# Will this change to a Trainium2 kernel pass its check?

The kernel runs 3 model parts in a row (whispd, granmoe, helium) on the 8 cores of one Trainium2 chip. It is written with Tile and Bass and kept as a source tree under src/, which a build step joins into one file. The check builds it, runs it in the instruction-level simulator with the race detector on, and compares the outputs with a reference. The source before the change passes.

## The change

~~~diff
--- a/src/common/consts.py
+++ b/src/common/consts.py
@@ -25,8 +25,6 @@
         fill = 1.0 if op == NE else HIDDEN
         pool.affine_select(out=out, in_=out, compare_op=op, fill=fill, base=0, pattern=[[-sign, n]], channel_multiplier=sign).then_inc(k.sem("consts.pool"), 1)
 def below_keys(k, lo, hi):
-    if lo == hi:
-        return
     k.dve.memset(k.t.keys_c[64:128, lo:hi], 1.0).then_inc(k.sem("consts.below"), hi - lo)
 def emit_folds(k):
     t, dve, d = k.t, k.dve, k.sem("consts.dve")
--- a/src/schedule.py
+++ b/src/schedule.py
@@ -50,22 +50,22 @@
     norms.first_gains(k)
     qkv.seed(k)
     biases.keys(k)
-    warm.spin(k, 12, bank=3)
     norms.turn_in(k)
+    cross_kv.product_keys(k, 0, index)
+    cross_kv.keys_copied(k, 0)
+    consts.below_keys(k, 3, 6)
+    cross_kv.product_values(k, 0, index)
+    cross_kv.values_copied(k, 0)
     qkv.queries(k, index)
     qkv.keys(k, index)
-    cross_kv.product_keys(k, 0, index)
-    cross_kv.product_values(k, 0, index)
-    cross_kv.values_copied(k, 0)
+    qkv.values(k, index)
     self_attn.scores(k)
     self_attn.maxima(k)
-    cross_kv.keys_copied(k, 0)
-    qkv.values(k, index)
-    self_attn.rows(k)
     cross_kv.turned(k, 1, index)
     cross_kv.lifted(k, 1)
+    consts.below_keys(k, 6, 12)
+    self_attn.rows(k)
     biases.values(k)
-    consts.below_keys(k, 3, 6)
     self_attn.shift(k)
     self_attn.mix(k)
     cross_kv.product_keys(k, 1, index)
@@ -84,7 +84,6 @@
             cross_kv.keys_copied(k, i)
         cross_kv.product_values(k, i, index)
         cross_kv.values_copied(k, i)
-        consts.below_keys(k, *((6, 8), (8, 10), (10, 12), (12, 12), (12, 12))[i - 1])
         if i == 2:
             out_proj.seed_x(k, index)
         if i % 2:
--- a/src/whispd/loads.py
+++ b/src/whispd/loads.py
@@ -30,10 +30,10 @@
     return [
         Load("x", k.t.x[0:96], k.ins["whispd_x"].rearrange("(p r) d -> r p d", p=2)),
         mem[0],
+        *_rows(k, "wck", "w_ck"),
+        *_rows(k, "wcv", "w_cv"),
         *_rows(k, "wq", "w_q"),
         *_rows(k, "wk", "w_k"),
-        *_rows(k, "wck", "w_ck"),
-        *_rows(k, "wcv", "w_cv"),
         *_rows(k, "wv", "w_v"),
         mem[1],
         mem[2],
~~~

## Review

The change reorders src/schedule.py, drops a warm spin, moves below_keys and reorders the loads. What does the unchanged schedule emit, in which order, and around which lines do the moved calls stand?

~~~text
$ cat -n src/schedule.py | sed -n '1,80p'
1	from src import pace
2	from src.common import consts, exchange, stream, tables, vectors, warm
3	from src.common.order import wait
4	from src.granmoe import combine, experts, fold
5	from src.granmoe import loads as granmoe_loads
6	from src.granmoe import tokens as granmoe_tokens
7	from src.helium import attend, cache, output
8	from src.helium import loads as helium_loads
9	from src.helium import qkv as helium_qkv
10	from src.helium import tokens as helium_tokens
11	from src.whispd import biases, cross_attn, cross_kv, cross_q, handover, loads, mlp, norms, out_proj, qkv, self_attn
12	NORM = 28
13	def emit(k):
14	    every = loads.weights(k) + granmoe_loads.weights(k) + helium_loads.weights(k)
15	    pace.set(every)
16	    index = {load.name: i for i, load in enumerate(every)}
17	    enter(k, every)
18	    whispd(k, index)
19	    granmoe(k, index)
20	    helium(k, index)
21	    settle(k)
22	def enter(k, every):
23	    stream.issue(k, every, 0, 1)
24	    vectors.fetch(k, k.sp, "gain", loads.group(k, "gain"))
25	    stream.issue(k, every, 1)
26	    tables.logs(k)
27	    k.locate()
28	    vectors.fetch(k, k.pool, "keys", loads.group(k, "keys"))
29	    consts.emit(k)
30	    consts.below_keys(k, 0, 3)
31	    vectors.fetch(k, k.pool, "values", loads.group(k, "values"))
32	    vectors.fetch(k, k.pool, "out", loads.below_x(k))
33	    exchange.meet(k)
34	    for name in ("cross", "mlp"):
35	        vectors.fetch(k, k.pool, name, loads.group(k, name))
36	    vectors.fetch(k, k.pool, "granmoe", granmoe_loads.vectors(k))
37	    vectors.fetch(k, k.pool, "helium", helium_loads.vectors(k))
38	def whispd(k, index):
39	    self_attention(k, index)
40	    cross_attention(k, index)
41	    feed_forward(k, index)
42	def self_attention(k, index):
43	    t = k.t
44	    wait(k, k.pe, ("consts.pool", 1), ("consts.dve", 2))
45	    warm.spin(k, 30, bank=3)
46	    norms.statistics(k, index)
47	    norms.normalize(k)
48	    cross_kv.turned(k, 0, index)
49	    cross_kv.lifted(k, 0)
50	    norms.first_gains(k)
51	    qkv.seed(k)
52	    biases.keys(k)
53	    warm.spin(k, 12, bank=3)
54	    norms.turn_in(k)
55	    qkv.queries(k, index)
56	    qkv.keys(k, index)
57	    cross_kv.product_keys(k, 0, index)
58	    cross_kv.product_values(k, 0, index)
59	    cross_kv.values_copied(k, 0)
60	    self_attn.scores(k)
61	    self_attn.maxima(k)
62	    cross_kv.keys_copied(k, 0)
63	    qkv.values(k, index)
64	    self_attn.rows(k)
65	    cross_kv.turned(k, 1, index)
66	    cross_kv.lifted(k, 1)
67	    biases.values(k)
68	    consts.below_keys(k, 3, 6)
69	    self_attn.shift(k)
70	    self_attn.mix(k)
71	    cross_kv.product_keys(k, 1, index)
72	    self_attn.turned(k)
73	    cross_kv.keys_copied(k, 1)
74	    out_proj.gather(k, "heads", t.mix_t, t.mix_all, ("self.dve", 7))
75	    source_tiles(k, index)
76	    out_proj.project(k, "heads", index, "wo", t.mix_all)
77	def source_tiles(k, index):
78	    for i in range(1, 6):
79	        if i < 5:
80	            cross_kv.turned(k, i + 1, index)
~~~

Lines 42 to 80 show the unchanged order: keys_copied 0 stands after self_attn.maxima, and below_keys (3, 6) follows biases.values. The first part of the schedule places the second below_keys at line 68 and the first at line 30. Which lines of src/ define, increment or wait for consts.below, and which ones touch keys_c?

~~~text
$ grep -rnE 'below|keys_c\b' src
src/schedule.py:30:    consts.below_keys(k, 0, 3)
src/schedule.py:32:    vectors.fetch(k, k.pool, "out", loads.below_x(k))
src/schedule.py:68:    consts.below_keys(k, 3, 6)
src/schedule.py:87:        consts.below_keys(k, *((6, 8), (8, 10), (10, 12), (12, 12), (12, 12))[i - 1])
src/common/consts.py:27:def below_keys(k, lo, hi):
src/common/consts.py:30:    k.dve.memset(k.t.keys_c[64:128, lo:hi], 1.0).then_inc(k.sem("consts.below"), hi - lo)
src/whispd/cross_attn.py:17:        wait(k, k.pe, *(((("cq.act", 2), ("kv.keys", 8), ("consts.below", 12)), (("kv.keys", 12),), ())[j]))
src/whispd/cross_attn.py:22:    chain(k.pe, bank[0:ROWS, :].rearrange("q (i r) -> q i r", i=4), [(t.queries_c[:, h, :], t.keys_c[:, 4 * j : 4 * j + 4, h, :])], opens=True).then_inc(k.sem("cross.s"), 1)
src/whispd/cross_attn.py:43:        last = k.pe.matmul(bank[:, i * 96 : i * 96 + 96], lhsT=t.keys_c[:, 4 * j + i, h, :], rhs=t.queries_c[:, h, :], start=i == 0, stop=True, skip_group_check=True)
src/whispd/cross_kv.py:41:    biases.keys_out(k, k.t.keys_c[0:E, i], k.ps[KEYS[i]], 0, 128, k.sem("kv.keys"))
src/whispd/cross_kv.py:51:        (flat(t.keys_c[0:E, OWN + lo : OWN + hi]), flat(t.keys_c[0:E, lo:hi])),
src/whispd/plan.py:43:    ("keys_c", [128, 12, 3, 128], BF16),
src/whispd/plan.py:54:OVER_KEYS, _ = lay("state", AT["keys_c"], [
src/whispd/plan.py:58:OWN, OVER_END = lay("state", AT["keys_c"] + 7680, [("own", [24, 768], BF16)])
src/whispd/loads.py:20:def below_x(k):
src/granmoe/plan.py:18:assert LOW_END <= before.AT["keys_c"]
src/granmoe/plan.py:19:HIGH, HIGH_END = lay("state", before.AT["keys_c"], [
src/granmoe/plan.py:24:assert HIGH_END <= before.AT["keys_c"] + 7680
src/helium/plan.py:53:assert LOW_END <= whispd.AT["keys_c"]
~~~

The grep showed that cross_attn.py line 17 waits for consts.below at 12. The diff names cross_kv for four of the moved calls. Which engines, banks and semaphores do turned, lifted, product_keys, keys_copied, product_values and values_copied use, and what does each wait for?

~~~text
$ cat -n src/whispd/cross_kv.py | sed -n '1,53p'
1	from src.common import exchange
2	from src.common.matmul import chain
3	from src.common.order import wait
4	from src.common.stream import need
5	from src.common.transpose import turn
6	from src.whispd import biases
7	from src.whispd.config import E, HEADS, WIDE
8	from src.whispd.qkv import pair_and_third
9	OWN = 6
10	PIECES = ((0, 2), (2, 4), (4, 6))
11	KEYS = (6, 0, 6, 5, 6, 5)
12	VALUES = (0, 2, 3, 2, 3, 2)
13	def values(t, i):
14	    return t.values_c[:, i, 0 : HEADS * WIDE].rearrange("p (h e) -> p h e", h=HEADS)
15	def turned(k, i, index):
16	    t = k.t
17	    need(k, k.pe, index, f"mem.{(0, 1, 1, 3, 3, 3)[i]}")
18	    wait(k, k.pe, ("kv.mem_t", i))
19	    turn(k.pe, [(k.pb[7][:, c * 128 : c * 128 + 128], t.mem[:, i, c:768:6]) for c in range(6)], t.ident).then_inc(k.sem("kv.turned"), 1)
20	def lifted(k, i):
21	    t = k.t
22	    wait(k, k.act, ("kv.turned", i + 1), ("kv.pv", max(i - 1, 0)))
23	    k.act.copy(out=t.mem_t[:, i % 2], in_=k.pb[7][:, 0:768].rearrange("p (c r) -> p c r", c=6)).then_inc(k.sem("kv.mem_t"), 1)
24	def product_keys(k, i, index):
25	    t, ps, mem_t = k.t, k.ps[KEYS[i]], k.t.mem_t[:, i % 2]
26	    if i == 0:
27	        need(k, k.pe, index, "wck.0")
28	        wait(k, k.pe, ("bias.dve", 2))
29	    wait(k, k.pe, ("kv.keys", max(2 * i - 2, 0)), ("kv.mem_t", i + 1))
30	    for n, (out, cols) in enumerate(pair_and_third(ps, 128)):
31	        last = chain(k.pe, out, [(t.wck[:, c, cols], mem_t[:, c, :]) for c in range(6)], opens=n == 0)
32	    last.then_inc(k.sem("kv.pk"), 1)
33	def product_values(k, i, index):
34	    t, mem_t = k.t, k.t.mem_t[:, i % 2]
35	    if i == 0:
36	        need(k, k.pe, index, "wcv.0")
37	    wait(k, k.pe, ("kv.vals", max(i - 1, 0)), ("kv.mem_t", i + 1))
38	    chain(k.pe, k.ps[VALUES[i]][:, 0:192], [(mem_t[:, c, :], t.wcv[:, c, :]) for c in range(6)], opens=True).then_inc(k.sem("kv.pv"), 1)
39	def keys_copied(k, i):
40	    wait(k, k.dve, ("kv.pk", i + 1), ("bias.dve", 2))
41	    biases.keys_out(k, k.t.keys_c[0:E, i], k.ps[KEYS[i]], 0, 128, k.sem("kv.keys"))
42	def values_copied(k, i):
43	    wait(k, k.act, ("kv.pv", i + 1))
44	    by_head = k.ps[VALUES[i]][:, 0:192].rearrange("r (h e) -> r h e", h=HEADS)
45	    k.act.copy(out=values(k.t, i)[:, :, 0:E], in_=by_head).then_inc(k.sem("kv.vals"), 1)
46	def piece(k, n):
47	    t, (lo, hi) = k.t, PIECES[n]
48	    wait(k, k.pool, ("kv.keys", 2 * hi), ("kv.vals", hi))
49	    flat = lambda ap: ap.rearrange("p i h e -> p (i h e)")
50	    exchange.across_halves(k, f"kv.in{n}", [
51	        (flat(t.keys_c[0:E, OWN + lo : OWN + hi]), flat(t.keys_c[0:E, lo:hi])),
52	        tuple(t.values_c[:, a + lo : a + hi].rearrange("p i w -> p (i w)") for a in (OWN, 0)),
53	    ])
~~~

Which tiles, banks and semaphores do scores, maxima, rows, shift, mix and turned of self_attn.py use, and what does each wait for?

~~~text
$ cat -n src/whispd/self_attn.py | sed -n '1,66p'
1	from src.common import softmax
2	from src.common.kinds import ds
3	from src.common.matmul import chain
4	from src.common.order import wait
5	from src.common.transpose import turn
6	from src.whispd.config import E, HEADS, ROWS, SCALE, WIDE
7	SHIFTED = (4, 2)
8	def scores(k):
9	    t, ps, pe = k.t, k.ps, k.pe
10	    ident = t.ident[0:ROWS, 0:ROWS]
11	    wait(k, pe, ("consts.pool", 3), ("consts.dve", 3), ("qkv.act", 2), ("qkv.dve", 2))
12	    for bank, heads in ((4, (0, 1)), (2, (2,))):
13	        n = len(heads)
14	        wide = t.mask[:, ds(k.at.pe_mask, 192)].rearrange("q (o r) -> q o r", o=1).broadcast_to([ROWS, n, 192])
15	        chain(pe, ps[bank][0:ROWS, 0 : n * 192].rearrange("q (h r) -> q h r", h=n), [(ident, wide)], opens=True)
16	        for i, h in enumerate(heads):
17	            last = chain(pe, ps[bank][0:ROWS, i * 192 : i * 192 + 192], [(t.queries[:, h, :], t.keys[:, h, :])])
18	        last.then_inc(k.sem("self.pe"), 1)
19	def maxima(k):
20	    t, ps = k.t, k.ps
21	    done, dve = k.sem("self.pe"), k.sem("self.dve")
22	    k.dve.wait_ge(done, 1)
23	    softmax.negated_max(k.dve, t.neg[:, 0:2], ps[4][0:ROWS, 0:384].rearrange("q (h r) -> q h r", h=2)).then_inc(dve, 1)
24	    k.dve.wait_ge(done, 2)
25	    softmax.negated_max(k.dve, t.neg[:, 2:3], ps[2][0:ROWS, 0:192]).then_inc(dve, 1)
26	def rows(k):
27	    t, ps, pe = k.t, k.ps, k.pe
28	    done = k.sem("self.pe")
29	    wait(k, pe, ("self.dve", 2))
30	    for h in range(HEADS):
31	        last = softmax.max_row(pe, ps[5][E : E + 1, h * 96 : h * 96 + 96], t.neg[:, h : h + 1], t.ident)
32	    last.then_inc(done, 1)
33	    k.act.wait_ge(done, 3)
34	    k.act.copy(out=t.queries[E : E + 1], in_=ps[5][E : E + 1, 0:288].rearrange("e (h q) -> e h q", h=3)).then_inc(k.sem("self.act"), 1)
35	def shift(k):
36	    t, ps, pe = k.t, k.ps, k.pe
37	    done = k.sem("self.pe")
38	    strip = t.mask_t[:].rearrange("r j q -> r (j q)")
39	    for j, bank in enumerate(SHIFTED):
40	        hidden = strip[:, ds(k.at.pe_mask + 96 * j, 96)].rearrange("r (o q) -> r o q", o=1).broadcast_to([ROWS, HEADS, 96])
41	        chain(pe, ps[bank][0:ROWS, 0:288].rearrange("r (h q) -> r h q", h=3), [(t.ident[0:ROWS, 0:ROWS], hidden)], opens=True)
42	    wait(k, pe, ("self.act", 1))
43	    for j, bank in enumerate(SHIFTED):
44	        for h in range(HEADS):
45	            last = chain(pe, ps[bank][0:ROWS, h * 96 : h * 96 + 96], [(t.keys[:, h, j * 96 : j * 96 + 96], t.queries[:, h, :])])
46	        last.then_inc(done, 1)
47	        k.act.wait_ge(done, 4 + j)
48	        softmax.weights(k.act, t.probs[:, j, :], ps[bank][0:ROWS, 0:288], SCALE).then_inc(k.sem("self.act"), 1)
49	def mix(k):
50	    t, ps, pe = k.t, k.ps, k.pe
51	    done = k.sem("self.pe")
52	    wait(k, pe, ("qkv.act", 3))
53	    for j in range(2):
54	        wait(k, pe, ("self.act", 2 + j))
55	        for h in range(HEADS):
56	            last = chain(pe, ps[5][0:ROWS, h * WIDE : h * WIDE + WIDE], [(t.probs[:, j, h * 96 : h * 96 + 96], t.values[:, j, h, :])], opens=j == 0 and h == 0)
57	    last.then_inc(done, 1)
58	    wait(k, k.dve, ("self.pe", 6), ("bias.dve", 3))
59	    mixed = ps[5][0:ROWS, 0 : HEADS * WIDE].rearrange("q (h e) -> q h e", h=HEADS)
60	    softmax.divide(k.dve, t.mixed[:].rearrange("q (h e) -> q h e", h=HEADS), mixed, t.inverse[:], k.sem("self.dve"), 2, t.v_bias[0:ROWS, 1, :])
61	def turned(k):
62	    t, done = k.t, k.sem("self.pe")
63	    wait(k, k.pe, ("self.dve", 6))
64	    turn(k.pe, [(k.pb[4][0:32, j * 96 : j * 96 + 96], t.mixed[:, j:192:6]) for j in range(6)], t.ident).then_inc(done, 1)
65	    k.dve.wait_ge(done, 7)
66	    k.dve.tensor_copy(out=t.mix_t[:], in_=k.pb[4][0:32, 0:576]).then_inc(k.sem("self.dve"), 1)
~~~

The change moves qkv.queries and qkv.keys behind the block 0 cross products, and qkv.values ahead of self_attn.scores. Which engines, banks and counts do seed, queries, keys and values in qkv.py use?

~~~text
$ cat -n src/whispd/qkv.py | sed -n '1,42p'
1	from src.common.kinds import ds
2	from src.common.matmul import chain, row
3	from src.common.order import wait
4	from src.common.prenorm import ORDER, ready
5	from src.common.stream import need
6	from src.whispd import biases
7	from src.whispd.config import B_Q, E, ROWS
8	def pair_and_third(bank, n):
9	    return ((bank[:, 0:n], slice(0, 2 * E)), (bank[0:E, n : 2 * n], slice(2 * E, 3 * E)))
10	def seed(k):
11	    wait(k, k.pe, ("vec.keys", 48))
12	    for i, (out, cols) in enumerate(pair_and_third(k.ps[4], ROWS)):
13	        row(k.pe, out, k.t.rows[0:1, B_Q + cols.start : B_Q + cols.stop], k.t.ones[0:1, 0:ROWS], opens=i == 0)
14	def queries(k, index):
15	    t, act, bank = k.t, k.sem("qkv.act"), k.ps[4]
16	    need(k, k.pe, index, "wq.0")
17	    mine = ds(k.at.pe_rows, ROWS)
18	    for out, cols in pair_and_third(bank, ROWS):
19	        for c in ORDER:
20	            if cols.start == 0:
21	                ready(k, k.pe, "ln_a", c)
22	            last = chain(k.pe, out, [(t.wq[:, c, cols], t.h_t[:, c, mine])])
23	    last.then_inc(k.sem("qkv.pe"), 1)
24	    k.act.wait_ge(k.sem("qkv.pe"), 1)
25	    k.act.copy(out=t.queries[0:E, 0:3:2, :], in_=bank[0:E, 0 : 2 * ROWS].rearrange("e (h q) -> e h q", h=2)).then_inc(act, 1)
26	    k.act.copy(out=t.queries[0:E, 1, :], in_=bank[E : 2 * E, 0:ROWS]).then_inc(act, 1)
27	def keys(k, index):
28	    t, pe = k.t, k.pe
29	    need(k, pe, index, "wk.0")
30	    for i, (out, cols) in enumerate(pair_and_third(k.ps[2], 2 * ROWS)):
31	        last = chain(pe, out, [(t.wk[:, c, cols], t.h_t[:, c, :]) for c in range(6)], opens=i == 0)
32	    last.then_inc(k.sem("qkv.pe"), 1)
33	    wait(k, k.dve, ("qkv.pe", 2), ("bias.dve", 2))
34	    biases.keys_out(k, t.keys[0:E], k.ps[2], 1, 2 * ROWS, k.sem("qkv.dve"))
35	def values(k, index):
36	    t, pe, bank = k.t, k.pe, k.ps[3]
37	    need(k, pe, index, "wv.0")
38	    for j in range(2):
39	        last = chain(pe, bank[0:ROWS, j * 192 : j * 192 + 192], [(t.h_t[:, c, j * 96 : j * 96 + 96], t.wv[:, c, :]) for c in range(6)], opens=j == 0)
40	    last.then_inc(k.sem("qkv.pe"), 1)
41	    k.act.wait_ge(k.sem("qkv.pe"), 3)
42	    k.act.copy(out=t.values[:, :, :, 0:E], in_=bank[0:ROWS, 0:384].rearrange("r (j h e) -> r j h e", j=2, h=3)).then_inc(k.sem("qkv.act"), 1)
~~~

The change moves the w_ck and w_cv rows ahead of w_q and w_k in loads.py. Which destinations, pieces and groups does this file give the loads?

~~~text
$ cat -n src/whispd/loads.py | sed -n '1,45p'
1	from src.common.stream import Load
2	from src.common.vectors import as_row, by_partition
3	from src.whispd import config as c
4	GAINS = {"g_a": c.GAIN_A, "b_a": c.BIAS_A, "g_c": c.GAIN_C, "b_c": c.BIAS_C, "g_m": c.GAIN_M, "b_m": c.BIAS_M}
5	ROWS = {"b_q": c.B_Q, "b_k": c.B_K, "b_v": c.B_V, "b_ck": c.B_CK, "b_cv": c.B_CV, "b_cq": c.B_CQ, "b_co": c.B_CO, "b_up": c.B_UP, "b_down": c.B_DOWN}
6	def vector(k, name):
7	    src = k.ins["whispd_" + name]
8	    if name in GAINS:
9	        return k.t.gains_in[:, GAINS[name] : GAINS[name] + 6], by_partition(src[:], 6)
10	    return k.t.rows[0:1, ROWS[name] : ROWS[name] + src.shape[0]], as_row(src[:])
11	GROUPS = {
12	    "gain": ("g_a", "b_a"),
13	    "keys": ("b_q", "b_ck", "b_k"),
14	    "values": ("b_cv", "b_v"),
15	    "cross": ("g_c", "b_c", "b_cq"),
16	    "mlp": ("b_co", "g_m", "b_m", "b_up", "b_down"),
17	}
18	def group(k, name):
19	    return [vector(k, v) for v in GROUPS[name]]
20	def below_x(k):
21	    return [(k.t.x[96:97, i, :], as_row(k.ins["whispd_b_o"][:])) for i in range(2)]
22	def _rows(k, dst, name, pieces=1):
23	    w, src, n = getattr(k.t, dst), k.ins["whispd_" + name].rearrange("(p c) n -> p c n", c=6), 6 // pieces
24	    return [Load(f"{dst}.{i}", w[:, n * i : n * i + n, :], src[:, n * i : n * i + n, :]) for i in range(pieces)]
25	def weights(k):
26	    mem = k.ins["whispd_mem"].rearrange("(p i) d -> p i d", p=128)
27	    mem = [Load(f"mem.{a}", k.t.mem[:, a:b, :], mem[:, a:b, :]) for a, b in ((0, 1), (1, 3), (3, 6))]
28	    down = k.ins["whispd_w_down"].rearrange("(m p) n -> p m n", p=128)
29	    down = [Load(f"wdown.{m}", k.t.wdown[:, m, :], down[:, m, :]) for m in range(6)]
30	    return [
31	        Load("x", k.t.x[0:96], k.ins["whispd_x"].rearrange("(p r) d -> r p d", p=2)),
32	        mem[0],
33	        *_rows(k, "wq", "w_q"),
34	        *_rows(k, "wk", "w_k"),
35	        *_rows(k, "wck", "w_ck"),
36	        *_rows(k, "wcv", "w_cv"),
37	        *_rows(k, "wv", "w_v"),
38	        mem[1],
39	        mem[2],
40	        *_rows(k, "wo", "w_o", 6),
41	        *_rows(k, "wcq", "w_cq"),
42	        *_rows(k, "wco", "w_co", 6),
43	        *_rows(k, "wup", "w_up", 6),
44	        *down,
45	    ]
~~~

biases.keys and biases.values surround the moved calls. Which tiles and waits do they and keys_out have, and on which engines?

~~~text
$ cat -n src/whispd/biases.py | sed -n '1,29p'
1	from src.common.kinds import ADD
2	from src.common.matmul import row
3	from src.common.order import wait
4	from src.whispd.config import B_CK, B_CV, B_K, B_V, E
5	def keys(k):
6	    t, dve, bank = k.t, k.dve, k.ps[6]
7	    for n, first in enumerate((B_CK, B_K)):
8	        for h in range(3):
9	            at, column = E if h == 1 else 0, 3 * n + h
10	            last = row(k.pe, bank[at : at + E, column : column + 1], t.rows[0:1, first + h * E : first + h * E + E], t.ones[0:1, 0:1], opens=column < 2)
11	    last.then_inc(k.sem("bias.pe"), 1)
12	    wait(k, dve, ("bias.pe", 1))
13	    by_head = bank[:, 0:6].rearrange("e (n h) -> e n h", n=2)
14	    for some, heads in ((slice(0, E), slice(0, 3, 2)), (slice(E, 2 * E), slice(1, 2))):
15	        dve.tensor_copy(out=t.k_bias[some, :, heads], in_=by_head[some, :, heads]).then_inc(k.sem("bias.dve"), 1)
16	def values(k):
17	    t, bank = k.t, k.ps[1]
18	    wait(k, k.pe, ("vec.values", 32))
19	    for n, first in enumerate((B_CV, B_V)):
20	        last = row(k.pe, bank[:, 192 * n : 192 * n + 192], t.ones[0:1, 0:128], t.rows[0:1, first : first + 192], opens=n == 0)
21	    last.then_inc(k.sem("bias.pe"), 1)
22	    wait(k, k.dve, ("bias.pe", 2))
23	    k.dve.tensor_copy(out=t.v_bias[:].rearrange("p n v -> p (n v)"), in_=bank[:, 0:384]).then_inc(k.sem("bias.dve"), 1)
24	def keys_out(k, out, bank, n, width, sem):
25	    t, dve = k.t, k.dve
26	    both = bank[0:E, 0 : 2 * width].rearrange("e (h r) -> e h r", h=2)
27	    wide = t.k_bias[0:E, n, 0:3:2].rearrange("e (h o) -> e h o", o=1).broadcast_to([E, 2, width])
28	    dve.tensor_tensor(out=out[:, 0:3:2, :], in0=both, in1=wide, op=ADD).then_inc(sem, 1)
29	    dve.tensor_scalar(out=out[:, 1, :], in0=bank[E : 2 * E, 0:width], scalar1=t.k_bias[E : 2 * E, n, 1:2], scalar2=None, op0=ADD).then_inc(sem, 1)
~~~

product_keys 0 follows norms.turn_in directly now, and the spin that stood before turn_in is gone. Which tiles, banks and counts do statistics, normalize, first_gains and turn_in use in norms.py?

~~~text
$ cat -n src/whispd/norms.py | sed -n '1,34p'
1	from src.common import prenorm
2	from src.common.order import wait
3	from src.common.stream import need
4	from src.whispd import config as c
5	from src.whispd.out_proj import residual
6	def _of(k, first):
7	    return k.t.gains[:, first : first + 6]
8	def _tiles(k):
9	    return [[(k.t.x[0:96, i, lo : lo + 384], lo, []) for lo in (0, 384)] for i in range(2)]
10	def statistics(k, index):
11	    need(k, k.dve, index, "x")
12	    prenorm.statistics(k, "ln_a", _tiles(k))
13	def normalize(k):
14	    prenorm.normalize(k, "ln_a", _tiles(k))
15	def first_gains(k):
16	    t = k.t
17	    k.dve.wait_ge(k.sem("vec.gain"), 32)
18	    k.dve.tensor_copy(out=t.gains[:, 0:12], in_=t.gains_in[:, 0:12]).then_inc(k.sem("gains.dve"), 1)
19	def turn_in(k):
20	    t = k.t
21	    k.dve.wait_ge(k.sem("gains.dve"), 1)
22	    k.act.wait_ge(k.sem("gains.dve"), 1)
23	    ready = [[("ln_a.dve", 8 + 2 * i), ("consts.pool", 1)] for i in range(2)]
24	    prenorm.transposed(k, "ln_a", 2, _of(k, c.GAIN_A), _of(k, c.BIAS_A), 2, t.h_t, ready)
25	def other_gains(k):
26	    wait(k, k.dve, ("vec.cross", 48), ("vec.mlp", 80))
27	    k.dve.tensor_copy(out=k.t.gains[:, 12:36], in_=k.t.gains_in[:, 12:36]).then_inc(k.sem("gains.dve"), 1)
28	    k.dve.wait_ge(k.sem("gains.dve"), 2)
29	    k.act.wait_ge(k.sem("gains.dve"), 2)
30	def before_cross(k):
31	    wait(k, k.pe, ("kv.vals", 6))
32	    prenorm.residual(k, "ln_c", residual(k, "heads"), _of(k, c.GAIN_C), _of(k, c.BIAS_C), 2, k.t.h_t[:, :, 0:96])
33	def before_mlp(k):
34	    prenorm.residual(k, "ln_m", residual(k, "heads2"), _of(k, c.GAIN_M), _of(k, c.BIAS_M), 2, k.t.h_t[:, :, 0:96])
~~~

The change reorders the list of loads whose index the products take. How does stream.py issue the loads, and how does it turn an index into a wait?

~~~text
$ cat -n src/common/stream.py | sed -n '1,18p'
1	RING = 8
2	class Load:
3	    def __init__(self, name, dst, src, after=(), ahead=RING):
4	        self.name, self.dst, self.src, self.after, self.ahead = name, dst, src, after, ahead
5	def slot(k, i):
6	    return k.sem(f"stream.{i % RING}")
7	def complete(k, engine, i):
8	    engine.wait_ge(slot(k, i), 16 * (i // RING + 1))
9	def issue(k, loads, first=0, end=None):
10	    for i, load in list(enumerate(loads))[first:end]:
11	        for name, count in load.after:
12	            k.sp.wait_ge(k.sem(name), count)
13	        for before in sorted({i - load.ahead, i - RING}):
14	            if before >= 0:
15	                complete(k, k.sp, before)
16	        k.sp.dma_start(out=load.dst, in_=load.src).then_inc(slot(k, i), 16)
17	def need(k, engine, index, name):
18	    complete(k, engine, index[name])
~~~

stream.py maps an index to slot i modulo 8 at 16 per lap. Lines 12 and 38 of cross_kv.py put product_values 0 in bank 0, and line 37 holds its waits on kv.vals and kv.mem_t. Which banks does prenorm.transposed write and who empties them?

~~~text
$ cat -n src/common/prenorm.py | sed -n '1,58p'
1	from src.common.kinds import ADD, FN, MUL, SUB
2	from src.common.order import wait
3	from src.common.transpose import turn
4	EPS = 1e-5
5	def statistics(k, name, tiles):
6	    t, d = k.t, k.sem(name + ".dve")
7	    for i, tile in enumerate(tiles):
8	        for j, (src, _, waits) in enumerate(tile):
9	            wait(k, k.dve, *waits)
10	            k.dve.bn_stats(out=t.ln_stats[:, i, j, :], in_=src).then_inc(d, 1)
11	        k.dve.wait_ge(d, 3 * i + 2)
12	        k.dve.bn_aggr(out=t.ln_mean[:, i, :], in_=t.ln_stats[:, i].rearrange("p a b -> p (a b)")).then_inc(d, 1)
13	        rstd(k, name, i)
14	def rstd(k, name, i):
15	    t, a = k.t, k.sem(name + ".act")
16	    wait(k, k.act, (name + ".dve", 3 * i + 3))
17	    k.act.activation(out=t.ln_rstd[:, i : i + 1], in_=t.ln_mean[:, i, 1:2], func=FN.Ln, bias=EPS).then_inc(a, 1)
18	    k.act.wait_ge(a, 2 * i + 1)
19	    k.act.activation(out=t.ln_rstd[:, i : i + 1], in_=t.ln_rstd[:, i : i + 1], func=FN.Exp, scale=-0.5).then_inc(a, 1)
20	def normalize(k, name, tiles):
21	    t, d = k.t, k.sem(name + ".dve")
22	    for i, tile in enumerate(tiles):
23	        k.dve.wait_ge(k.sem(name + ".act"), 2 * i + 2)
24	        for src, first, _ in tile:
25	            xn = t.xn[:, i, first : first + src.shape[-1]]
26	            k.dve.tensor_scalar(out=xn, in0=src, scalar1=t.ln_mean[:, i, 0:1], scalar2=t.ln_rstd[:, i : i + 1], op0=SUB, op1=MUL).then_inc(d, 1)
27	def normalize_banks(k, name, tile):
28	    t, d = k.t, k.sem(name + ".dve")
29	    (one, _, _), (two, first, _) = tile
30	    k.dve.wait_ge(k.sem(name + ".act"), 2)
31	    k.dve.scalar_tensor_tensor(out=t.ln_shift[:], in0=t.ln_mean[:, 0, 0:1], scalar=-1.0, in1=t.ln_rstd[:, 0:1], op0=MUL, op1=MUL).then_inc(d, 1)
32	    k.dve.tensor_scalar(out=t.xn[:, 0, 0:first], in0=one, scalar1=t.ln_mean[:, 0, 0:1], scalar2=t.ln_rstd[:, 0:1], op0=SUB, op1=MUL).then_inc(d, 1)
33	    wait(k, k.act, (name + ".dve", 4))
34	    k.act.activation(out=t.xn[:, 0, first:768], in_=two, func=FN.Identity, scale=t.ln_rstd[:, 0:1], bias=t.ln_shift[:, 0:1]).then_inc(k.sem(name + ".act"), 1)
35	def transposed(k, name, m, gain, bias, bank, out, ready_at):
36	    t, rows = k.t, 96 * m
37	    for i in range(m):
38	        wait(k, k.pe, *ready_at[i])
39	        for part in (0, 1):
40	            dst = k.pb[bank + part]
41	            last = turn(k.pe, [(dst[:, c * rows + i * 96 : c * rows + i * 96 + 96], t.xn[:, i, 3 * part + c : 768 : 6]) for c in range(3)], t.ident)
42	            if i == m - 1:
43	                last.then_inc(k.sem(name + ".pe"), 1)
44	    k.dve.wait_ge(k.sem(name + ".pe"), 1)
45	    for c in range(3):
46	        src = k.pb[bank][:, c * rows : (c + 1) * rows]
47	        k.dve.tensor_scalar(out=out[:, c, :], in0=src, scalar1=gain[:, c : c + 1], scalar2=bias[:, c : c + 1], op0=MUL, op1=ADD).then_inc(k.sem(name + ".lo"), 1)
48	    k.act.wait_ge(k.sem(name + ".pe"), 2)
49	    for c in range(3, 6):
50	        src = k.pb[bank + 1][:, (c - 3) * rows : (c - 2) * rows]
51	        k.act.activation(out=out[:, c, :], in_=src, func=FN.Identity, scale=gain[:, c : c + 1], bias=bias[:, c : c + 1]).then_inc(k.sem(name + ".hi"), 1)
52	def residual(k, name, tile, gain, bias, bank, out):
53	    statistics(k, name, [tile])
54	    normalize_banks(k, name, tile)
55	    transposed(k, name, 1, gain, bias, bank, out, [[(name + ".dve", 5), (name + ".act", 3)]])
56	ORDER = (0, 3, 1, 4, 2, 5)
57	def ready(k, engine, name, c):
58	    engine.wait_ge(k.sem(name + (".lo" if c < 3 else ".hi")), c % 3 + 1)
~~~

prenorm.py lines 40 to 50 with norms.py line 24 place turn_in in banks 2 and 3, not in bank 0 or 6. The change takes away the spin of 12 in bank 3 and calls below_keys with 3, 3 and 6 blocks. What do the constants in consts.py write, and in which engine order?

~~~text
$ cat -n src/common/consts.py | sed -n '1,41p'
1	from src.common.kinds import ADD, FREE, GE, NE
2	from src.common.order import wait
3	HIDDEN = -float(2**100)
4	def emit(k):
5	    t, dve, pool, d = k.t, k.dve, k.pool, k.sem("consts.dve")
6	    dve.memset(t.ident[:], 0.0)
7	    dve.memset(t.seat[0:96], 0.0)
8	    dve.memset(t.seat[96:97], 1.0)
9	    dve.memset(t.mask[:, 0:192], 0.0)
10	    dve.memset(t.mask[:, 192:288], HIDDEN)
11	    dve.memset(t.mask_t[:, 0:2, :], 0.0)
12	    dve.memset(t.mask_t[:, 2, :], HIDDEN).then_inc(d, 1)
13	    dve.memset(t.ones_col[:], 1.0)
14	    dve.memset(t.quarter[:], 0.25)
15	    dve.memset(t.ones[:], 1.0).then_inc(d, 1)
16	    dve.memset(t.values[:, :, :, 64], 1.0)
17	    dve.memset(t.values_c[:, 0:6, 64:208], 1.0)
18	    for tensor, value in ((t.keys, 1.0), (t.queries, 0.0), (t.queries_c, 0.0)):
19	        last = dve.memset(tensor[64:128], value)
20	    last.then_inc(d, 1)
21	    wait(k, pool, ("consts.dve", 1))
22	    selects = ((t.ident[:], NE, 1, 128), (t.mask[:, 96:192], GE, 1, 96), (t.mask_t[:, 1, :], GE, -1, 96), (t.seat[0:96], NE, 1, 96))
23	    for step, (out, op, sign, n) in enumerate(selects):
24	        wait(k, pool, ("consts.pool", step))
25	        fill = 1.0 if op == NE else HIDDEN
26	        pool.affine_select(out=out, in_=out, compare_op=op, fill=fill, base=0, pattern=[[-sign, n]], channel_multiplier=sign).then_inc(k.sem("consts.pool"), 1)
27	def below_keys(k, lo, hi):
28	    if lo == hi:
29	        return
30	    k.dve.memset(k.t.keys_c[64:128, lo:hi], 1.0).then_inc(k.sem("consts.below"), hi - lo)
31	def emit_folds(k):
32	    t, dve, d = k.t, k.dve, k.sem("consts.dve")
33	    with k.nc.allow_low_precision(reason="sums of one 1 and zeros"):
34	        for out, rows, n in ((t.fold24, 96, 24), (t.fold16, 128, 16), (t.fold3, 24, 3)):
35	            copies = t.ident[0:rows, 0:rows].rearrange("r (c i) -> r i c", i=n)
36	            dve.tensor_reduce(out=out[:], in_=copies, axis=FREE, op=ADD).then_inc(d, 1)
37	        dve.tensor_tensor(out=t.batch[:], in0=t.ident[0:64, 0:24], in1=t.ident[0:64, 32:56], op=ADD).then_inc(d, 1)
38	    wait(k, dve, ("consts.dve", 7))
39	    dve.memset(t.strip[:], 0.0).then_inc(d, 1)
40	    wait(k, dve, ("consts.dve", 8))
41	    dve.tensor_copy(out=t.strip[:, 168:192], in_=t.ident[0:24, 0:24]).then_inc(d, 1)
~~~

cross_kv.piece sends blocks of keys_c[0:E] through exchange.across_halves to blocks from 6 on, which the earlier memset also covers in partitions 64 to 127. Whether the exchange and the memset meet depends on E. Which values do E, HEADS, WIDE and ROWS have in the configuration of whispd?

~~~text
$ cat -n src/whispd/config.py | sed -n '1,13p'
1	HEADS, E, ROWS, D = 3, 64, 96, 768
2	SCALE = 0.125
3	WIDE = E + 1
4	TILES = 12
5	B_Q, B_K, B_V, B_CQ, B_CK, B_CV = (192 * i for i in range(6))
6	B_CO, B_DOWN, B_UP = (1152 + 768 * i for i in range(3))
7	GAIN_A, BIAS_A, GAIN_C, BIAS_C, GAIN_M, BIAS_M = (6 * i for i in range(6))
8	SPEC = {
9	    "whispd_mem": ("hbm", None),
10	    **{f"whispd_w_{n}": (None, ("core_a", "core_b")) for n in ("q", "k", "v", "cq", "ck", "cv", "up")},
11	    **{f"whispd_b_{n}": (("core_a", "core_b"),) for n in ("q", "k", "v", "cq", "ck", "cv", "up")},
12	    "whispd_w_down": (("core_a", "core_b"), None),
13	}
~~~

cross_attn.py line 17 asks for all 12 below counts; no line printed bounds a then_inc of 6. Does the changed kernel pass the build, the race detector and the comparison?

## Verdict

1. The change runs the block 0 cross products before the queries, drops a spin, moves qkv.values before scores, fills keys_c in calls of 3, 3 and 6 blocks, and moves wck and wcv ahead of wq and wk.
2. Banks: turn_in uses banks 2 and 3 (norms.py 24). The early products use 6 and 0 (cross_kv.py 11-12). Bank 6 waits for bias.dve 2 (line 28). keys and values enter banks 2 and 3 after queries waited for all six ln_a parts (qkv.py 19-21). Bank 0 is reused after kv.mem_t 2, which ACT posts behind values_copied 0.
3. Overwrite of values_c: the ACT copy follows kv.pv 1, behind bias.dve 2, which DVE posts after the memset (consts.py 17).
4. keys_c: the memset takes partitions 64 to 127; the exchange takes 0 to 63 (E = 64).
5. Count: 3 + 3 + 6 = 12 meets cross_attn.py 17; the DVE memset is the one increment.
6. Cycle: DVE waits for kv.pk 1; PE needs wck, kv.mem_t 1 and bias.dve 2, all issued earlier. rows follows turned 1 on PE and lifted 1 on ACT, in agreement.
7. Loads: indices 2 to 5 stay in the first lap of eight slots; need looks names up.
8. Heaviest risk: step 2, closed. Open but light: a bound on an increment of 6.

Forecast: passes.

## The check

~~~text
tile_stack_whispd_granmoe_helium.py: 47 modules, 1716 lines
Relative error of output 0 in the simulator: 4.685e-03
Relative error of output 1 in the simulator: 5.387e-03
Relative error of output 2 in the simulator: 6.384e-03
1 passed
~~~

## What the pass rests on

The changed kernel passed, with relative errors from 4.685e-03 to 6.384e-03. Before the change the queries stood between biases.keys and product_keys 0, and their ln_a.lo waits followed the bias copies on DVE; now line 28 of cross_kv.py stands without that cover. Does the race detector object when that PE wait is taken away?

Line 28 of cross_kv.py makes PE wait for bias.dve 2 before product_keys 0 overwrites bank 6, from which DVE copies k_bias (biases.py lines 13 to 15). The old order also covered this through qkv.queries, whose ln_a.lo waits come from DVE instructions behind those copies. In the new order some of the earlier PE waits, ln_a.dve 8 and 10, kv.mem_t 1 and the wck load, come from work that does not follow the copies. Without line 28 the DVE reads and the PE writes of bank 6 have no order, so the race detector should stop the run.

~~~diff
--- a/src/whispd/cross_kv.py
+++ b/src/whispd/cross_kv.py
@@ -25,7 +25,6 @@
     t, ps, mem_t = k.t, k.ps[KEYS[i]], k.t.mem_t[:, i % 2]
     if i == 0:
         need(k, k.pe, index, "wck.0")
-        wait(k, k.pe, ("bias.dve", 2))
     wait(k, k.pe, ("kv.keys", max(2 * i - 2, 0)), ("kv.mem_t", i + 1))
     for n, (out, cols) in enumerate(pair_and_third(ps, 128)):
         last = chain(k.pe, out, [(t.wck[:, c, cols], mem_t[:, c, :]) for c in range(6)], opens=n == 0)
~~~

The build should pass and the run should end in a data race: the race detector likely names bank 6 of PSUM, with a PE matmul of product_keys (cross_kv.py line 30) against a DVE tensor_copy at biases.py line 15.

~~~text
tile_stack_whispd_granmoe_helium.py: 47 modules, 1715 lines
E   concourse.bass_interp.WorkerRaceCondition: Worker process crashed during simulation: 1 (exit code 1), 2 (exit code 1), 3 (exit code 1), 4 (exit code 1), 5 (exit code 1), 6 (exit code 1), 7 (exit code 1), 8 (exit code 1)
E   Worker 1 raised bass_rust.PsumBankConflict: PSUM bank conflict (core 0): PE WRITE(banks) and the earlier DVE READ(banks) both use PSUM bank 6, partitions 0-31, and nothing orders them: the earlier instruction is DVE instruction #28 and engine PE is only synchronized with DVE instructions through #26. Two engines may not access one 2048-byte PSUM bank within the same 32-partition quadrant at the same time, reads included and whether or not their bytes overlap (here partitions 0-63 on DVE and 0-127 on PE): the bank is one single-ported RAM per partition and the hardware does not arbitrate. On trn2 the NEFF runs to completion and NRT reports TRAINIUM_NC_ERROR_TYPE_PSUM_COLLISION (NRT_EXEC_COMPLETED_WITH_ERR, code 1004), a colliding read can return corrupted data and a colliding Activation or DVE write is mostly dropped; measured for every pairing of a PE write, an Activation read or write and a DVE read or write in one block, clean across quadrants and across banks. Order the two with a semaphore wait, or put them on different banks. (neuron-cc's scheduler fences such pairs, in a pa
E   Prior Instruction I-599 : DVE TensorCopy wait:S[bias.pe]>=1 out=[dt.float32@timed_kernel/k_bias_120_set:[[6, 64], [3, 2], [2, 2]]] in=[dt.float32@banks_set+3072:[[4096, 64], [3, 2], [2, 2]]]  update:S[bias.dve]++1 layer=timed_kernel
E   Current Instruction I-630 :  PE Matmult wait:S[kv.mem_t]>=1 out=[dt.float32@banks_set+3072:[[4096, 128], [1, 128]]] in=[dt.bfloat16@timed_kernel/mem_t_142_set:[[1536, 128], [1, 128]], dt.bfloat16@timed_kernel/wck_110_set:[[1152, 128], [1, 128]]] start_tensor_calc=True stop_tensor_calc=False tile_size=(128, 128) tile_position=(0, 0)  layer=timed_kernel
E   Prior READ AP: PhysicalAccessPattern(ap=[[4096, 64], [3, 2], [2, 2]], offset=3072, dtype=dt.float32, dynamic_ap_info=None, memref='banks', memsetref='banks_set', shape_register=None, bass_ap=None)
E   Current WRITE AP: PhysicalAccessPattern(ap=[[4096, 128], [1, 128]], offset=3072, dtype=dt.float32, dynamic_ap_info=None, memref='banks', memsetref='banks_set', shape_register=None, bass_ap=None)
E   Prior Instruction Traceback:
E     File "test_sim_stack_whispd_granmoe_helium.py", line 1161, in test_tile_stack_whispd_granmoe_helium
E       _rtest()
E     File "test_sim_stack_whispd_granmoe_helium.py", line 867, in test_tile_stack_whispd_granmoe_helium
E       _ret = tile_stack_whispd_granmoe_helium_kernel(tc, ins, outs)
E     File "src/main.py:24, in tile_stack_whispd_granmoe_helium_kernel
E       schedule__emit(k)
E     File "src/schedule.py:18, in schedule__emit
E       schedule__whispd(k, index)
E     File "src/schedule.py:39, in schedule__whispd
E       schedule__self_attention(k, index)
E     File "src/schedule.py:52, in schedule__self_attention
E       whispd_biases__keys(k)
E     File "src/whispd/biases.py:15, in whispd_biases__keys
E       dve.tensor_copy(out=t.k_bias[some, :, heads], in_=by_head[some, :, heads]).then_inc(k.sem("bias.dve"), 1)
E   Current Instruction Traceback:
E     File "test_sim_stack_whispd_granmoe_helium.py", line 1161, in test_tile_stack_whispd_granmoe_helium
E       _rtest()
E     File "test_sim_stack_whispd_granmoe_helium.py", line 867, in test_tile_stack_whispd_granmoe_helium
E       _ret = tile_stack_whispd_granmoe_helium_kernel(tc, ins, outs)
E     File "src/main.py:24, in tile_stack_whispd_granmoe_helium_kernel
E       schedule__emit(k)
E     File "src/schedule.py:18, in schedule__emit
E       schedule__whispd(k, index)
E     File "src/schedule.py:39, in schedule__whispd
E       schedule__self_attention(k, index)
E     File "src/schedule.py:54, in schedule__self_attention
E       whispd_cross_kv__product_keys(k, 0, index)
E     File "src/whispd/cross_kv.py:30, in whispd_cross_kv__product_keys
E       last = common_matmul__chain(k.pe, out, [(t.wck[:, c, cols], mem_t[:, c, :]) for c in range(6)], opens=n == 0)
E     File "src/common/matmul.py:4, in common_matmul__chain
E       last = pe.matmul(out, lhsT=lhs_t, rhs=rhs, start=opens and i == 0, stop=i == len(pairs) - 1, skip_group_check=True)
E   (The other workers' errors are in this exception's `raised`, and on stderr.)
1 failed
~~~

## Why

In the changed order product_keys 0 follows norms.turn_in directly and writes PSUM bank 6, from which DVE copies k_bias (biases.py line 15). Line 28 of cross_kv.py makes PE wait for bias.dve 2, which those copies post. The changed kernel passed with this wait. With only that line removed, worker 1 raised PsumBankConflict on bank 6: the copy was DVE instruction 28, and PE was synchronized with DVE only through 26. The runs do not isolate the other parts of the change, such as the keys_c fills or the load order, and none tries the old order without line 28. To carry away: bank 6 passed safely from the bias copies to product_keys 0 while PE waited for bias.dve 2, and the changed order failed once that wait was gone.

Read before the verdict: src/schedule.py:1-80, src/whispd/cross_kv.py:1-53, src/whispd/self_attn.py:1-66, src/whispd/qkv.py:1-42, src/whispd/loads.py:1-45, src/whispd/biases.py:1-29, src/whispd/norms.py:1-34, src/common/stream.py:1-18, src/common/prenorm.py:1-58, src/common/consts.py:1-41, src/whispd/config.py:1-13.
